# Will this change to a Trainium2 kernel pass its check?

The kernel runs 3 model parts in a row (fastc, vitl, phimoe) on the 8 cores of one Trainium2 chip. It is written with Tile and Bass and kept as a source tree under src/, which a build step joins into one file. The check builds it, runs it in the instruction-level simulator with the race detector on, and compares the outputs with a reference. The source before the change passes.

## The change

~~~diff
--- a/src/common/memory.py
+++ b/src/common/memory.py
@@ -80,7 +80,6 @@
     "vl_c": (2048, "enter", "enter"),
     "vl_rinv": (209536, "enter", "vattend"),
     "vl_up2": (12288, "enter", "enter"),
-    "ph_gb_rows": (27648, "enter", "keys"),
     "vl_b_up": (12544, "enter", "pattend"),
     "vl_PT0": (2048, "vattend", "vattend"),
     "vl_PT1": (6144, "vattend", "vattend"),
@@ -89,8 +88,6 @@
     "vl_xr": (24576, "enter", "project"),
     "vl_b_down": (35840, "vattend", "project"),
     "ph_cols": (210752, "keys", "pattend"),
-    "ph_gb": (210784, "keys", "pattend"),
-    "ph_own_rows": (211904, "keys", "leave"),
     "ident32": (210944, "keys", "pattend"),
     "ph_mask": (211456, "keys", "pattend"),
     "ph_tiles16": (211520, "keys", "keys"),
@@ -106,7 +103,7 @@
     "vl_n_xn0": (38016, "project", "project"),
     "vl_hT": (40096, "project", "pattend"),
     "ph_last_send": (59392, "project", "mlp"),
-    "vl_down3": (43008, "keys", "leave"),
+    "ph_wq": (43008, "keys", "pattend"),
     "ph_last_got": (28672, "project", "mlp"),
     "vl_hid0": (2048, "mlp", "leave"),
     "vl_hid1": (4096, "mlp", "leave"),
@@ -116,7 +113,6 @@
     "ph_last_hid": (60928, "mlp", "mlp"),
     "ph_share": (12800, "mlp", "pattend"),
     "ph_shares": (22528, "mlp", "pattend"),
-    "ph_y1T": (29184, "pattend", "leave"),
     "ph_xT": (15680, "pattend", "pattend"),
     "ph_c": (15936, "pattend", "pattend"),
     "ph_sq": (16448, "pattend", "pattend"),
@@ -125,6 +121,7 @@
     "ph_cn": (16768, "pattend", "pattend"),
     "ph_scaled": (17280, "pattend", "pattend"),
     "ph_hT": (18304, "pattend", "pattend"),
+    "ph_res": (18816, "pattend", "leave"),
     "ph_raw": (18944, "pattend", "pattend"),
     "ph_qk": (19104, "pattend", "pattend"),
     "ph_vT": (19264, "pattend", "pattend"),
@@ -139,7 +136,7 @@
     "ph_mix": (22176, "pattend", "leave"),
     "ph_mix_all": (26624, "pattend", "leave"),
     "ph_mixT": (13376, "leave", "leave"),
-    "ph_y2_all": (22528, "leave", "leave"),
+    "ph_y2_all": (27648, "leave", "leave"),
 }
 def verify(sizes):
     index = STAGES.index
--- a/src/common/stream.py
+++ b/src/common/stream.py
@@ -24,7 +24,8 @@
     def place(self, name, slot, inner, k, n):
         return self.m.arena.on(name, [128, k, n], BF16, RING_AT + (slot % RING) * SLOT + inner)
     def add_at(self, name, slot, offset, src, group=None):
-        t = self.m.arena.on(name, [128, src.shape[0] // 128, src.shape[1]], BF16, offset)
+        shape = [128, src.shape[0] // 128, src.shape[1]]
+        t = self.m.arena.at(name, shape, BF16) if offset is None else self.m.arena.on(name, shape, BF16, offset)
         self.load(name, slot, t, [(t[:, :, :], src.rearrange("(k p) n -> p k n", p=128))], group)
         return t
     def load(self, name, slot, tensor, moves, group=None):
--- a/src/phimoe/attend.py
+++ b/src/phimoe/attend.py
@@ -18,7 +18,7 @@
     s_new = dve.did(nc.vector.tensor_tensor(h.s_new[:, :], ps, h.mask[:, :], ALU.add))
     dve.wait(pe.did(last))
     sT = dve.did(nc.vector.tensor_copy(out=h.sT[:, :, :], in_=by_key.rearrange("p t h b -> p t (h b)")))
-    own.down(4)
+    own.down(2)
     pe.wait(sT)
     for t in range(2):
         last = nc.tensor.transpose(m.arena.bank(6)[0:64, 256 + t * 128 : 384 + t * 128], h.sT[:, t, :], h.ident32[:, :])
@@ -46,7 +46,7 @@
     dve.wait(pe.did(nc.tensor.transpose(ps[0:OWN, 128:192], h.Pn[:, 256:272], m.const.ident[0:64, 0:64])))
     dve.did(nc.vector.tensor_copy(out=h.PT_new[:, :], in_=ps[0:OWN, 128:192]))
     t = dve.did(nc.vector.tensor_copy(out=h.PT[:, :, :].rearrange("p t c -> p (t c)"), in_=ps[:, 0:128]))
-    own.down(4)
+    own.down(2)
     out = m.arena.bank(6)[:, 0:64]
     cols, weights = out.rearrange("p (h b) -> p h b", b=OWN), h.PT[:, :, :].rearrange("p t (h b) -> p t h b", b=OWN)
     pe.wait(v_new, t)
@@ -61,11 +61,11 @@
         own.begin(done)
         qk, v_new = qkv(m, h, own, rows(m, h, own))
         Pn = softmax(m, h, *scores(m, h, own, qk, v_new))
-        own.down(18)
+        own.down(9)
         made = mix(m, h, own, Pn, v_new)
         done.at(m.pe.now(), m.const.ident, h.shares, h.avg, h.ones, h.diag, h.xT, h.sq, h.hT, h.wq, h.wk, h.wv, h.rot, h.raw, h.qk, h.keys, h.sT, h.ident32,
                 h.Pn, h.vT, h.v_new, h.PT, h.PT_new, h.values, m.arena.pairs[3])
-        done.at(made, h.xT, h.c, h.sq, h.y1T, h.root, h.diag, h.ident32, h.cn, h.gb, h.scaled, h.hT, h.raw, h.qk, h.sT, h.s_new, h.mask, h.stats,
+        done.at(made, h.xT, h.c, h.sq, h.res, h.root, h.diag, h.ident32, h.cn, h.cols.cols, h.scaled, h.hT, h.raw, h.qk, h.sT, h.s_new, h.mask, h.stats,
                 h.P, h.Pn, h.PT, h.PT_new, h.mix, m.arena.pairs[3])
         done.act = [h.vT, h.v_new, h.P, h.s_new, h.stats, m.const.half, m.arena.pairs[3]]
         done.pool = [h.root, m.const.half]
--- a/src/phimoe/leave.py
+++ b/src/phimoe/leave.py
@@ -11,13 +11,13 @@
     nc, pe, act = m.nc, m.pe, m.act
     ps = m.arena.bank(6)[0:ROWS, 0:256]
     with section(m, "ph_leave") as done:
-        for k in range(8):
-            nc.tensor.matmul(ps[:, k:256:8], lhsT=h.y1T[:, k, :], rhs=h.own_rows[:, :], start=k == 0, stop=False)
+        for j in range(2):
+            nc.tensor.matmul(ps[:, 128 * j : 128 * j + 128], lhsT=h.res[:, j, :], rhs=m.const.ident[:, :], start=j == 0, stop=False)
         for k in range(16):
             t = nc.tensor.matmul(ps, lhsT=h.mixT[:, k, :], rhs=h.wo[:, k, :], start=False, stop=k == 15)
         act.wait(pe.did(t))
         act.did(nc.scalar.copy(out=h.y2_all[:, 0, :], in_=ps))
-        done.pe = [h.y1T, h.own_rows, h.mixT, h.wo, m.arena.pairs[3]]
+        done.pe = [h.res, h.mixT, h.wo, m.const.ident, m.arena.pairs[3]]
         done.act = [h.y2_all, m.arena.pairs[3]]
 def mix_to_all(h):
     return to_all(h.mix_all[:, :, :], h.mix[:, :], "R p f -> S p R f")
--- a/src/phimoe/prepare.py
+++ b/src/phimoe/prepare.py
@@ -12,19 +12,13 @@
         dve.did(g.memset(h.ones[:, :], 1.0))
         for j in range(4):
             self.tiles = dve.did(g.tensor_copy(out=h.tiles16[:, j, :], in_=c.ident[0:OWN, 0:OWN]))
-        dve.did(g.tensor_copy(out=h.own_rows[:, :], in_=c.ident[:, m.ds((m.pid_dve & 3) * 32, 32)]))
-        ps = m.arena.bank16(4)[:, 64:96].rearrange("p (k r) -> p k r", r=4)
-        for k in range(8):
-            last = nc.tensor.transpose(ps[:, k, :], h.gb_rows[:, k:1024:8], c.ident[0:4, 0:4])
-        dve.wait(m.pe.did(last))
-        self.gb = dve.did(g.tensor_copy(out=h.gb[:, :, :], in_=ps))
         dve.wait(h.cols.turn(m, 5))
         dve.wait(dve.did(g.tensor_scalar(h.rot[:, :], c.ident[:, :], cos, None, ALU.mult)))
         dve.did(g.tensor_scalar(h.rot[0:64, 64:128], c.ident[0:64, 0:64], sin[0:64, :], None, ALU.mult))
         dve.did(g.tensor_scalar(h.rot[64:128, 0:64], c.minus[64:128, 64:128], sin[64:128, :], None, ALU.mult))
     def mask(self, m, h):
         nc, pe, dve, ps = m.nc, m.pe, m.dve, m.arena.bank(4)[0:64, 0:OWN]
-        pe.wait(self.tiles, self.gb)
+        pe.wait(self.tiles)
         dve.wait(pe.did(nc.tensor.matmul(ps, lhsT=h.tiles16[:, :, :].rearrange("b h c -> b (h c)"), rhs=m.const.ident[0:OWN, 0:OWN], start=True, stop=True)))
         dve.did(nc.vector.tensor_scalar(h.mask[:, :], ps, 1.0, 1e30, ALU.subtract, ALU.mult))
 def turn_keys(m, h, blocks):
@@ -42,7 +36,7 @@
 def prepare(m, h):
     with section(m, "ph_prepare") as done:
         Constants(m, h).mask(m, h)
-        done.pe = [h.cols.rows, h.gb_rows, h.tiles16, m.const.ident, m.arena.pairs[2]]
-        done.dve = [h.ones, h.gb, h.own_rows, h.cols.cols, h.mask, h.rot, h.tiles16, m.const.ident, m.const.minus, m.arena.pairs[2]]
+        done.pe = [h.cols.rows, h.tiles16, m.const.ident, m.arena.pairs[2]]
+        done.dve = [h.ones, h.cols.cols, h.mask, h.rot, h.tiles16, m.const.ident, m.const.minus, m.arena.pairs[2]]
         done.pool = [h.ident32, h.avg, h.root, m.const.ident]
 
--- a/src/phimoe/qkv.py
+++ b/src/phimoe/qkv.py
@@ -17,7 +17,7 @@
     raw = dve.did(nc.vector.tensor_copy(out=h.raw[:, :, :].rearrange("p h b -> p (h b)"), in_=raw_ps))
     act.wait(ready[1])
     vT = act.did(nc.scalar.copy(out=h.vT[:, :], in_=v_ps))
-    own.down(6)
+    own.down(3)
     turned = m.arena.bank(6)[:, 336 : 336 + 5 * OWN]
     pe.wait(raw)
     dve.wait(pe.did(nc.tensor.matmul(turned, lhsT=h.rot[:, :], rhs=h.raw[:, :, :], start=True, stop=True)))
@@ -26,6 +26,6 @@
     pe.wait(vT)
     act.wait(pe.did(nc.tensor.transpose(pv, h.vT[:, :], m.const.ident[:, :])))
     v_new = act.did(nc.scalar.copy(out=h.v_new[:, :], in_=pv))
-    own.down(4)
+    own.down(2)
     return qk, v_new
 
--- a/src/phimoe/rows.py
+++ b/src/phimoe/rows.py
@@ -21,7 +21,7 @@
     by_row = lambda x: x.unsqueeze(1).to_broadcast(one)
     dve.wait(dve.did(nc.vector.tensor_tensor(h.c[:, :, :], h.xT[:, :, :], by_row(mean), ALU.subtract)))
     squares = dve.did(nc.vector.tensor_tensor(h.sq[:, :, :], h.c[:, :, :], h.c[:, :, :], ALU.mult))
-    dve.did(nc.vector.tensor_copy(out=h.y1T[:, :, :], in_=y1))
+    dve.did(nc.vector.tensor_copy(out=h.res[:, :, :], in_=y1[:, m.ds((m.pid_dve & 3) * 2, 2), :]))
     own.up(2)
     var = m.arena.bank(7)[0:OWN, 32:33]
     pe.wait(squares)
@@ -32,14 +32,14 @@
     dve.wait(pool.did(nc.gpsimd.tensor_tensor(h.root[:, 1:2], h.root[:, 0:1], m.const.half[:, 0:1], ALU.pow)))
     diag = dve.did(nc.vector.tensor_scalar(h.diag[:, :], h.ident32[0:OWN, 0:OWN], h.root[0:OWN, 1:2], None, ALU.mult))
     own.up(1)
-    own.down(6)
+    own.down(3)
     roots = m.arena.bank(7)[:, 64 : 64 + OWN]
     pe.wait(diag)
     dve.wait(pe.did(nc.tensor.matmul(roots, lhsT=h.ones[:, :], rhs=h.diag[:, :], start=True, stop=True)))
     dve.wait(dve.did(nc.vector.tensor_tensor(h.cn[:, :, :], h.c[:, :, :], by_row(roots), ALU.mult)))
-    gain, bias = (h.gb[:, :, 2 * j : 2 * j + 2].rearrange("p k c -> p c k").unsqueeze(3).to_broadcast(wide) for j in range(2))
+    gain, bias = (h.cols.cols[:, 16 * j : 16 * j + 16].rearrange("p (c k) -> p c k", c=2).unsqueeze(3).to_broadcast(wide) for j in range(2))
     dve.wait(dve.did(nc.vector.tensor_tensor(h.scaled[:, :, :, :], h.cn[:, :, :].unsqueeze(1).to_broadcast(wide), gain, ALU.mult)))
     t = dve.did(nc.vector.tensor_tensor(h.hT[:, :, :, :], h.scaled[:, :, :, :], bias, ALU.add))
-    own.down(14)
+    own.down(6)
     return t
 
--- a/src/phimoe/state.py
+++ b/src/phimoe/state.py
@@ -6,9 +6,7 @@
 class Phimoe:
     def __init__(self, m, stream):
         at, i = m.arena.at, m.ins
-        self.cols = Columns(m, "ph", [], spare=2)
-        self.gb_rows, self.gb = at("ph_gb_rows", [4, 1024], BF16), at("ph_gb", [128, 8, 4], F32)
-        self.own_rows = at("ph_own_rows", [128, 32], BF16)
+        self.cols = Columns(m, "ph", [(k, i["phimoe_" + k]) for k in ("g_a", "b_a")], spare=2)
         self.ident32 = at("ident32", [128, 128], F32)
         self.mask = at("ph_mask", [64, OWN], F32)
         self.tiles16 = at("ph_tiles16", [OWN, 4, OWN], BF16)
@@ -29,7 +27,7 @@
         self.diag = at("ph_diag", [OWN, OWN], F32)
         self.ones = at("ph_ones", [OWN, 128], F32)
         self.cn = at("ph_cn", [128, 8, OWN], F32)
-        self.y1T = at("ph_y1T", [128, 8, ROWS], BF16)
+        self.res = at("ph_res", [128, 2, ROWS], BF16)
         self.scaled = at("ph_scaled", [128, 2, 8, OWN], F32)
         self.hT = at("ph_hT", [128, 2, 8, OWN], BF16)
         self.raw = at("ph_raw", [128, 5, OWN], BF16)
@@ -47,20 +45,13 @@
         self.mix_all = at("ph_mix_all", [128, 8, 64], BF16)
         self.mixT = at("ph_mixT", [128, 16, ROWS], BF16)
         self.y2_all = at("ph_y2_all", [ROWS, 8, 256], BF16)
-        self.wq, self.wk, self.wv = (self.weight(m, stream, k, s, b, i["phimoe_w_" + k]) for k, s, b in (("q", 16, 7 * SLOT), ("k", 17, 0), ("v", 17, 4096)))
-        self.wo = stream.add_at("ph_wo", 18, RING_AT + 8192, i["phimoe_w_o"])
-    @staticmethod
-    def weight(m, stream, k, slot, inner, src):
-        t = m.arena.on("ph_w" + k, [128, 16, src.shape[1]], BF16, RING_AT + inner)
-        stream.load("ph_w" + k, slot, t, [(t[:, :, :].rearrange("p (c k) n -> p c (k n)", c=2), src.rearrange("(c p k) n -> p c (k n)", p=128, k=8))], "q" if k == "q" else "kv")
-        return t
+        self.wq = stream.add_at("ph_wq", 16, None, i["phimoe_w_q"])
+        self.wk, self.wv, self.wo = (stream.add_at("ph_w" + c, s, RING_AT + b, i["phimoe_w_" + c], "kv") for c, s, b in (("k", 17, 0), ("v", 17, 4096), ("o", 18, 8192)))
     def load_small(self, batch, m):
         q, i, r = m.nc.sync, m.ins, self.cols.n - 2
         table = m.nc.inline_tensor(m.np.array([[r == 7] for r in range(8)], dtype="float32"), name="ph_last_core")
         batch.load(q, self.flag, (self.flag[:, :], table[m.ds(m.pid, 1), :].to_broadcast([128, 1])))
         self.cols.load(batch, q, [(self.cols.rows[r + j : r + j + 1, c : c + 64], i[k]) for j, k in enumerate(("phimoe_cos", "phimoe_sin")) for c in (0, 64)])
-    def load_late(self, batch, q, ins):
-        batch.load(q, self.gb_rows, *[(self.gb_rows[2 * j : 2 * j + 2, :], ins["phimoe_" + k].rearrange("(c n) -> c n", c=2)) for j, k in enumerate(("g_a", "b_a"))])
     def load(self, m, done):
         for t, k in ((self.keys, "phimoe_k_past"), (self.values, "phimoe_v_past")):
             batch = Batch(m, done, k)
--- a/src/schedule.py
+++ b/src/schedule.py
@@ -57,14 +57,14 @@
     with opened(m, outs, 2, "aside") as cc:
         cc.point_to_point(m, plan, outs)
     stream.start(7, 13, 14)
-    v.load_late(m, h)
+    v.load_late(m)
     with opened(m, [v.mix_got[:, :, :]], 1) as cc:
         vl_attend.attend(m, v)
         cc.send(vl_attend.to_owners(v))
     store_rows(m, f, y0_all)
     prepare(m, h)
     turn_keys(m, h, (2, 3))
-    stream.start(15, behind=(v.mix_got,))
+    stream.start(16, behind=(v.mix_got,))
     own = Own(m, v)
     with opened(m, [h.last_got[:, :, :]], 1, "last") as cc:
         project(m, v, h, own)
@@ -72,23 +72,22 @@
     with opened(m, [h.shares[:, :, :]], 1) as cc:
         last_mlp(m, v, h, own)
         cc.send(shares_to_all(h))
-    stream.start(17, behind=(h.last_got,))
-    stream.start(16, 18, behind=(h.shares,))
+    stream.start(17, 15, 18, behind=(h.shares,))
     return own
 def phimoe(m, v, h, own):
     y1, y2 = [(t[:, :, :], t[:, 0, :]) for t in v.y1_all], (h.y2_all[:, :, :], h.y2_all[:, 0, :])
-    with opened(m, [out for out, _ in y1[:2]], 2, "aside") as cc:
+    with opened(m, [h.mix_all[:, :, :]], 1) as cc:
         ph_attend.attend(m, h, own)
-        cc.gather(m, *y1[:2])
-    with opened(m, [h.mix_all[:, :, :]], 1) as cc:
         cc.send(mix_to_all(h))
-    with opened(m, [*(out for out, _ in y1[2:]), y2[0]], len(PIECES) - 1, "aside") as cc:
+    with opened(m, [*(out for out, _ in y1), y2[0]], len(PIECES) + 1, "aside") as cc:
         rest(m, v, own, 32 - own.k)
-        cc.gather(m, y1[2])
+        cc.gather(m, y1[0])
         collect(m, h)
+        rest(m, v, own, 32)
+        cc.gather(m, y1[1])
         rest(m, v, own, 64)
         leave(m, h)
-        cc.gather(m, *y1[3:], y2)
+        cc.gather(m, *y1[2:], y2)
     for _ in on_core_0(m, SP):
         for (first, width, _), (out, _) in zip(PIECES, y1):
             m.nc.sync.dma_start(out=m.outs[1][:, first : first + width].rearrange("(r p) f -> p r f", p=128), in_=out)
--- a/src/vitl/config.py
+++ b/src/vitl/config.py
@@ -3,5 +3,5 @@
 OWN = 128
 EPS = 1e-5
 SLOPE = 1.702
-PIECES = ((0, 256, 4), (256, 256, 0), (512, 256, 2), (768, 128, 5), (896, 128, 4))
+PIECES = ((0, 512, 4), (512, 256, 0), (768, 128, 2), (896, 128, 5))
 
--- a/src/vitl/last.py
+++ b/src/vitl/last.py
@@ -16,7 +16,7 @@
         done.at(pe.now(), h.last_got, v.up[0])
         x = m.arena.bank(7)[:, 0:256]
         for k in range(8):
-            last = nc.tensor.transpose(x[:, ROWS * k : ROWS * k + ROWS], v.xb[rows, k:1024:8], h.ident32[rows, rows])
+            last = nc.tensor.transpose(x[:, ROWS * k : ROWS * k + ROWS], v.xb[rows, 128 * k : 128 * k + 128], h.ident32[rows, rows])
         dve.wait(pe.did(last))
         kept = dve.did(nc.vector.tensor_scalar(h.last_x[:, :], x, h.flag[:, 0:1], None, ALU.mult))
         own.up(1)
@@ -25,7 +25,7 @@
             pe.wait(hid)
             for k in range(8):
                 for j in range(4):
-                    last = nc.tensor.matmul(share[:, ROWS * k : ROWS * k + ROWS], lhsT=v.down[0][:, j, k:1024:8], rhs=h.last_hid[:, j, :], start=j == 0, stop=j == 3)
+                    last = nc.tensor.matmul(share[:, ROWS * k : ROWS * k + ROWS], lhsT=v.down[0][:, j, 128 * k : 128 * k + 128], rhs=h.last_hid[:, j, :], start=j == 0, stop=j == 3)
                     if k < 7 or j < 3:
                         yield
             ended.append(pe.did(last))
@@ -36,6 +36,5 @@
         done.at(hid, h.last_hid, v.b_up, m.arena.pairs[3])
         done.at(made, h.last_x, h.flag, h.share, m.arena.pairs[3])
         own.up(11)
-        own.down(28)
         own.end()
 
--- a/src/vitl/state.py
+++ b/src/vitl/state.py
@@ -40,8 +40,7 @@
                                             for j, k in enumerate("qkv") for h in range(2)])
         self.wo = stream.add("vl_wo", 7, 0, i["vitl_w_o"])
         up, down = (i["vitl_w_" + k].rearrange("(k p) n -> p k n", p=128) for k in ("up", "down"))
-        self.up = [stream.place(f"vl_up{j}", 8 + j, 0, 8, 1024) for j in range(4)]
-        self.down = [stream.place(f"vl_down{j}", 12 + j, 0, 8, 1024) for j in range(3)] + [at("vl_down3", [128, 8, 1024], BF16)]
+        self.up, self.down = ([stream.place(f"vl_{n}{j}", s + j, 0, 8, 1024) for j in range(4)] for n, s in (("up", 8), ("down", 12)))
         for j in range(4):
             parts = [(0, m.pid, 4), (4, (m.pid & 6) + ((m.pid + 1) & 1), 4)] if j == 0 else [(0, ((m.pid & 6) + 2 * j) & 6, 8)]
             stream.load(f"vl_up{j}", 8 + j, self.up[j], [(self.up[j][:, :, 128 * t : 128 * (t + n)], up[:, :, m.ds(u * 512, 128 * n)]) for t, u, n in parts])
@@ -53,12 +52,11 @@
         rows = lambda k, h: ins[f"vitl_{k}_a"][512 * h : 512 * h + 512].rearrange("(p k) -> p k", k=4)
         batch.load(q, self.gb16, *[(self.gb16[:, j, 4 * h : 4 * h + 4], rows(k, h)) for j, k in enumerate("gb") for h in range(2)])
         batch.load(q, self.bv, (self.bv[:, :], ins["vitl_b_v"].unsqueeze(0)))
-    def load_late(self, m, h):
+    def load_late(self, m):
         q, i = m.nc.sync, m.ins
         with section(m, "vl_load_late") as done:
             batch = Batch(m, done, "late")
             batch.load(q, self.b_o, (self.b_o[0:1, :], i["vitl_b_o"].unsqueeze(0)))
             batch.load(q, self.b_down, (self.b_down[:, :], i["vitl_b_down"].unsqueeze(0).to_broadcast([128, 1024])))
-            h.load_late(batch, q, i)
             batch.end()
 
~~~

## Review

The diff moves ph_wq and ph_y2_all in the arena, adds ph_res, reorders stream starts and changes own.down counts. src/common/memory.py holds the placement table the diff edits. Which offset and stage interval does each name have in the second half of that table, and what does its verify function check?

~~~text
$ cat -n src/common/memory.py | sed -n '72,151p'
72	    "vl_kT": (47104, "ffn2", "vattend"),
73	    "vl_cols": (209152, "ffn2", "project"),
74	    "vl_gain": (209920, "ffn2", "ffn2"),
75	    "vl_bv2": (210240, "ffn2", "enter"),
76	    "fc_cT0": (16064, "out", "enter"),
77	    "fc_cT1": (16704, "out", "enter"),
78	    "fc_y01": (41984, "out", "vattend"),
79	    "vl_bias": (209952, "out", "enter"),
80	    "vl_c": (2048, "enter", "enter"),
81	    "vl_rinv": (209536, "enter", "vattend"),
82	    "vl_up2": (12288, "enter", "enter"),
83	    "ph_gb_rows": (27648, "enter", "keys"),
84	    "vl_b_up": (12544, "enter", "pattend"),
85	    "vl_PT0": (2048, "vattend", "vattend"),
86	    "vl_PT1": (6144, "vattend", "vattend"),
87	    "vl_mix_send": (18432, "vattend", "project"),
88	    "vl_mix_got": (20480, "vattend", "mlp"),
89	    "vl_xr": (24576, "enter", "project"),
90	    "vl_b_down": (35840, "vattend", "project"),
91	    "ph_cols": (210752, "keys", "pattend"),
92	    "ph_gb": (210784, "keys", "pattend"),
93	    "ph_own_rows": (211904, "keys", "leave"),
94	    "ident32": (210944, "keys", "pattend"),
95	    "ph_mask": (211456, "keys", "pattend"),
96	    "ph_tiles16": (211520, "keys", "keys"),
97	    "ph_rot": (211648, "keys", "pattend"),
98	    "ph_avg": (14912, "keys", "pattend"),
99	    "ph_ones": (15168, "keys", "pattend"),
100	    "vl_mixT": (22528, "project", "project"),
101	    "vl_xb": (31744, "project", "leave"),
102	    "vl_n_stats": (37888, "project", "project"),
103	    "vl_n_mv": (27648, "project", "project"),
104	    "vl_n_rstd": (27680, "project", "project"),
105	    "vl_shift": (27712, "project", "project"),
106	    "vl_n_xn0": (38016, "project", "project"),
107	    "vl_hT": (40096, "project", "pattend"),
108	    "ph_last_send": (59392, "project", "mlp"),
109	    "vl_down3": (43008, "keys", "leave"),
110	    "ph_last_got": (28672, "project", "mlp"),
111	    "vl_hid0": (2048, "mlp", "leave"),
112	    "vl_hid1": (4096, "mlp", "leave"),
113	    "vl_hid2": (6144, "mlp", "leave"),
114	    "vl_hid3": (8192, "mlp", "leave"),
115	    "ph_last_x": (59904, "mlp", "mlp"),
116	    "ph_last_hid": (60928, "mlp", "mlp"),
117	    "ph_share": (12800, "mlp", "pattend"),
118	    "ph_shares": (22528, "mlp", "pattend"),
119	    "ph_y1T": (29184, "pattend", "leave"),
120	    "ph_xT": (15680, "pattend", "pattend"),
121	    "ph_c": (15936, "pattend", "pattend"),
122	    "ph_sq": (16448, "pattend", "pattend"),
123	    "ph_diag": (16704, "pattend", "pattend"),
124	    "ph_root": (13312, "keys", "pattend"),
125	    "ph_cn": (16768, "pattend", "pattend"),
126	    "ph_scaled": (17280, "pattend", "pattend"),
127	    "ph_hT": (18304, "pattend", "pattend"),
128	    "ph_raw": (18944, "pattend", "pattend"),
129	    "ph_qk": (19104, "pattend", "pattend"),
130	    "ph_vT": (19264, "pattend", "pattend"),
131	    "ph_v_new": (19296, "pattend", "pattend"),
132	    "ph_sT": (19552, "pattend", "pattend"),
133	    "ph_s_new": (20064, "pattend", "pattend"),
134	    "ph_P": (20128, "pattend", "pattend"),
135	    "ph_Pn": (21216, "pattend", "pattend"),
136	    "ph_PT": (21760, "pattend", "pattend"),
137	    "ph_PT_new": (22016, "pattend", "pattend"),
138	    "ph_stats": (22144, "pattend", "pattend"),
139	    "ph_mix": (22176, "pattend", "leave"),
140	    "ph_mix_all": (26624, "pattend", "leave"),
141	    "ph_mixT": (13376, "leave", "leave"),
142	    "ph_y2_all": (22528, "leave", "leave"),
143	}
144	def verify(sizes):
145	    index = STAGES.index
146	    spans = [(name, at, at + sizes[name], index(held[i]), index(held[i + 1])) for name, (at, *held) in PLAN.items() for i in range(0, len(held), 2)]
147	    for i, (name, lo, hi, first, last) in enumerate(spans):
148	        assert hi <= RING_AT or lo >= FIXED_AT + SLOT and hi <= SLAB, name
149	        for other, lo2, hi2, first2, last2 in spans[i + 1 :]:
150	            apart = hi <= lo2 or hi2 <= lo or last < first2 or last2 < first
151	            assert apart, f"{name} and {other} want the same bytes at the same time"
~~~

The diff edits add_at in src/common/stream.py. How do start, load, groups and the behind argument order the weight loads?

~~~text
$ cat -n src/common/stream.py | sed -n '1,60p'
1	from src.common.engines import section, whole
2	from src.common.memory import RING, RING_AT, SLOT
3	from src.common.names import BF16
4	def hold(m, tensors):
5	    if tensors:
6	        m.nc.sync.keepalive_nop([m.nc.sync.lower_ap(whole(t)) for t in tensors])
7	class Batch:
8	    def __init__(self, m, done, name):
9	        self.done, self.sem, self.count, self.tensors = done, m.tc.alloc_semaphore("in_" + name), 0, []
10	    def load(self, queue, tensor, *moves):
11	        for out, src in moves:
12	            queue.dma_start(out=out, in_=src).then_inc(self.sem, 16)
13	        self.count += 16 * len(moves)
14	        self.tensors.append(tensor)
15	    def end(self):
16	        self.done.more[(self.sem, self.count)] = self.tensors
17	class Stream:
18	    def __init__(self, m):
19	        self.m, self.loads, self.sems = m, {}, {}
20	    def add(self, name, slot, inner, src, group=None):
21	        t = self.place(name, slot, inner, src.shape[0] // 128, src.shape[1])
22	        self.load(name, slot, t, [(t[:, :, :], src.rearrange("(k p) n -> p k n", p=128))], group)
23	        return t
24	    def place(self, name, slot, inner, k, n):
25	        return self.m.arena.on(name, [128, k, n], BF16, RING_AT + (slot % RING) * SLOT + inner)
26	    def add_at(self, name, slot, offset, src, group=None):
27	        t = self.m.arena.on(name, [128, src.shape[0] // 128, src.shape[1]], BF16, offset)
28	        self.load(name, slot, t, [(t[:, :, :], src.rearrange("(k p) n -> p k n", p=128))], group)
29	        return t
30	    def load(self, name, slot, tensor, moves, group=None):
31	        self.loads.setdefault(slot, []).append((group or name, tensor, moves))
32	    def start(self, *slots, behind=()):
33	        with section(self.m, "load") as done:
34	            hold(self.m, behind)
35	            self.emit(done, *slots)
36	            next(iter(done.more.values())).extend(behind)
37	    def emit(self, done, *slots, first=None):
38	        for s in slots:
39	            groups = {}
40	            for group, tensor, moves in self.loads.pop(s):
41	                groups.setdefault(group, []).append((tensor, moves))
42	            for n, (group, loads) in enumerate(groups.items()):
43	                if first is not None and n >= first:
44	                    self.loads.setdefault(s, []).extend((group, *load) for load in loads)
45	                    continue
46	                sem, count = self.sem(s, group), 0
47	                for tensor, moves in loads:
48	                    for out, src in moves:
49	                        self.m.nc.sync.dma_start(out=out, in_=src).then_inc(sem, 16)
50	                        count += 16
51	                done.more[(sem, count)] = [tensor for tensor, _ in loads]
52	    def sem(self, slot, group):
53	        place, groups = slot % RING, self.sems.setdefault(slot % RING, {})
54	        names = groups.setdefault(slot, [])
55	        if group not in names:
56	            names.append(group)
57	        n = names.index(group)
58	        if (place, n) not in self.sems:
59	            self.sems[place, n] = self.m.tc.alloc_semaphore(f"in_{place}_{n}")
60	        return self.sems[place, n]
~~~

The diff puts ph_wq at 43008 for keys to pattend and ph_res at 18816, directly below ph_raw at 18944, and gives the new order of slots 16, 17, 15, 18. Which entries of the first half of memory.py lie in 43008 to 59392, and what are STAGES, RING and SLOT?

~~~text
$ cat -n src/common/memory.py | sed -n '1,71p'
1	STAGES = ("start", "ffn1", "heads", "attend", "conv", "ffn2", "out",
2	          "enter", "vattend", "keys", "project", "mlp",
3	          "pattend", "leave")
4	SLAB = 212_000
5	RING_AT, SLOT, RING = 61_440, 16_384, 8
6	FIXED_AT = RING_AT + RING * SLOT
7	PLAN = {
8	    "ident": (0, "start", "leave"),
9	    "minus": (256, "start", "keys"),
10	    "pick": (512, "start", "project"),
11	    "half": (1856, "start", "pattend"),
12	    "fc_early_rows": (2048, "start", "ffn1"),
13	    "fc_up_rows_f1": (6144, "start", "ffn1"),
14	    "fc_up_rows_f2": (7168, "start", "ffn1"),
15	    "fc_taps_rows": (3072, "start", "heads"),
16	    "fc_rows": (2432, "start", "heads"),
17	    "fc_bias_rows": (4096, "start", "ffn2"),
18	    "fc_angles": (9216, "start", "ffn1"),
19	    "fc_mix_got": (16000, "start", "conv"),
20	    "fc_n_stats": (18048, "start", "out"),
21	    "fc_n_mv": (18112, "start", "out"),
22	    "fc_n_rstd": (18144, "start", "out"),
23	    "fc_n_xn0": (18176, "start", "out"),
24	    "fc_n_xn1": (19200, "start", "out"),
25	    "fc_mask": (32704, "start", "conv"),
26	    "fc_xin0": (32768, "start", "ffn1"),
27	    "fc_xin1": (33792, "start", "ffn1"),
28	    "fc_rinv": (60896, "start", "attend"),
29	    "tops": (210976, "start", "vattend"),
30	    "fc_early_cols": (2304, "ffn1", "ffn1"),
31	    "fc_b_ups_f1": (2880, "ffn1", "ffn1"),
32	    "fc_b_ups_f2": (2944, "ffn1", "ffn2"),
33	    "fc_cols": (2688, "ffn1", "ffn2"),
34	    "fc_taps_cols": (3328, "ffn1", "heads"),
35	    "fc_trig": (8192, "ffn1", "ffn1"),
36	    "fc_x": (9856, "ffn1", "out"),
37	    "fc_hT": (20224, "ffn1", "ffn2"),
38	    "fc_diag": (21568, "ffn1", "conv"),
39	    "fc_trigT": (30784, "ffn1", "heads"),
40	    "fc_rot": (31424, "ffn1", "heads"),
41	    "fc_hid": (34816, "ffn1", "ffn1", "ffn2", "ffn2"),
42	    "fc_wqk": (40960, "ffn1", "heads"),
43	    "fc_qT": (53760, "ffn1", "attend"),
44	    "fc_kT": (56352, "ffn1", "attend"),
45	    "fc_V": (58912, "ffn1", "attend"),
46	    "fc_raw": (13952, "heads", "heads"),
47	    "fc_straight": (35328, "heads", "heads"),
48	    "fc_turned": (36608, "heads", "heads"),
49	    "fc_qk": (49152, "heads", "attend"),
50	    "fc_v0": (51712, "heads", "attend"),
51	    "fc_v1": (52736, "heads", "attend"),
52	    "fc_mix_send": (13952, "attend", "conv"),
53	    "fc_PT0": (32768, "attend", "attend"),
54	    "fc_PT1": (36224, "attend", "attend"),
55	    "fc_rest": (60256, "attend", "attend"),
56	    "fc_part": (60768, "attend", "attend"),
57	    "fc_bc_g_out": (6144, "conv", "out"),
58	    "fc_bc_b_out": (7168, "conv", "out"),
59	    "fc_gate": (32768, "conv", "conv"),
60	    "fc_u": (35456, "conv", "conv"),
61	    "vl_c_all0": (51200, "conv", "enter"),
62	    "vl_c_all1": (56320, "conv", "enter"),
63	    "vl_rows": (208896, "conv", "ffn2"),
64	    "vl_bv": (209984, "conv", "out"),
65	    "vl_gb16": (209408, "conv", "out"),
66	    "ph_rows": (210496, "conv", "keys"),
67	    "ph_flag": (209440, "conv", "mlp"),
68	    "vl_V": (13952, "ffn2", "vattend"),
69	    "vl_b_o": (25600, "ffn2", "project"),
70	    "fc_y00": (40960, "ffn2", "vattend"),
71	    "vl_qT": (43008, "ffn2", "vattend"),
~~~

stream.py shows that a semaphore is shared by place, that is slot modulo RING, and by group number, and that start passes its behind tensors to keepalive_nop. How does src/vitl/mlp.py walk the down pieces, what do own.down, own.up and rest count, and which tiles does the end hand over?

~~~text
$ cat -n src/vitl/mlp.py | sed -n '1,53p'
1	from src.common.engines import Banks, section
2	from src.common.names import ACT, ALU
3	from src.common.norms import in_turn
4	from src.vitl.config import PIECES, SLOPE
5	class Own:
6	    def __init__(self, m, v):
7	        self.m, self.v, self.t, self.piece, self.k = m, v, 0, 0, 0
8	    def begin(self, done, banks=(0, 1, 2, 3)):
9	        self.done, self.banks, self.made, self.used = done, Banks(self.m, banks), {}, {}
10	    def end(self):
11	        for tick, tensor in self.used.values():
12	            self.done.at(tick, tensor)
13	    def use(self, tick, *tensors):
14	        for t in tensors:
15	            self.used[tick[0], id(t)] = tick, t
16	    def up(self, n, hT={}, between=iter(())):
17	        m, v, nc = self.m, self.v, self.m.nc
18	        for t in range(self.t, self.t + n):
19	            b, w = self.banks.take(), v.up[t // 8]
20	            ps = m.arena.bank(b)[:, 0:128]
21	            for i, k in enumerate(in_turn(8)):
22	                m.pe.wait(hT.get(k))
23	                next(between, None)
24	                last = nc.tensor.matmul(ps, lhsT=w[:, k, t % 8 * 128 : t % 8 * 128 + 128], rhs=v.hT[:, k, :], start=i == 0, stop=i == 7)
25	            ready = m.pe.did(last)
26	            m.act.wait(ready)
27	            self.made[t] = m.act.did(nc.scalar.activation(out=v.hid[t // 8][:, t % 8, :], in_=ps, func=ACT.Silu, scale=SLOPE, bias=v.b_up[:, t : t + 1]))
28	            self.banks.give(b, self.made[t])
29	            self.use(ready, w, v.hT, m.arena.pairs[b // 2])
30	            self.use(self.made[t], v.hid[t // 8], v.b_up, m.arena.pairs[b // 2])
31	        self.t += n
32	    def down(self, n):
33	        m, v, nc = self.m, self.v, self.m.nc
34	        for i in range(n):
35	            (first, width, b), k = PIECES[self.piece], self.k
36	            ps, pair = m.arena.bank(b)[:, 0:width], m.arena.pairs[b // 2]
37	            m.pe.wait(self.made.get(k), None if k else self.banks.free.get(b))
38	            last = nc.tensor.matmul(ps, lhsT=v.hid[k // 8][:, k % 8, :], rhs=v.down[k // 8][:, k % 8, first : first + width], start=k == 0, stop=k == 31)
39	            self.k = (k + 1) % 32
40	            if k % 8 == 7 or i == n - 1:
41	                ready = m.pe.did(last)
42	                self.use(ready, v.hid[k // 8], v.down[k // 8], pair)
43	            if k == 31:
44	                m.dve.wait(ready)
45	                y1 = v.y1_all[self.piece]
46	                made = m.dve.did(nc.vector.scalar_tensor_tensor(y1[:, 0, :], ps, 1 / SLOPE, v.xb[:, first : first + width], ALU.mult, ALU.add))
47	                self.use(made, y1, v.xb, pair)
48	                self.piece += 1
49	def rest(m, v, own, n):
50	    with section(m, "vl_rest") as done:
51	        own.begin(done)
52	        own.down(n)
53	        own.end()
~~~

The sections collect done entries with at, act, pe, dve, pool and more. How does src/common/engines.py turn these into entries of tiles and semaphores?

~~~text
$ cat -n src/common/engines.py | sed -n '1,51p'
1	from contextlib import contextmanager
2	class Line:
3	    def __init__(self, sem, engine):
4	        self.engine, self.sem, self.n, self.seen = engine, sem, 0, {}
5	    def did(self, ins):
6	        ins.then_inc(self.sem, 1)
7	        self.n += 1
8	        return self, self.n
9	    def wait(self, *ticks):
10	        for tick in ticks:
11	            if tick is None:
12	                continue
13	            line, n = tick
14	            if self.seen.get(line, 0) < n:
15	                self.engine.wait_ge(line.sem, n)
16	                self.seen[line] = n
17	    def now(self):
18	        return self, self.n
19	class Done:
20	    def __init__(self):
21	        self.pe, self.act, self.dve, self.pool, self.more = [], [], [], [], {}
22	    def at(self, tick, *tensors):
23	        line, n = tick
24	        self.more.setdefault((line.sem, n), []).extend(tensors)
25	@contextmanager
26	def section(m, name):
27	    lines = {"pe": m.pe, "act": m.act, "dve": m.dve, "pool": m.pool}
28	    for line in lines.values():
29	        line.n, line.seen = 0, {}
30	    done, table = Done(), {}
31	    with m.tc.tile_critical(name=name, done=table):
32	        yield done
33	        for key, line in lines.items():
34	            tensors = getattr(done, key)
35	            assert line.n > 0 or not tensors, (name, key)
36	            if line.n:
37	                table.setdefault((line.sem, line.n), []).extend(whole(t) for t in tensors)
38	        for key, tensors in done.more.items():
39	            table.setdefault(key, []).extend(whole(t) for t in tensors)
40	def whole(t):
41	    return t[(slice(None),) * len(t.shape)]
42	class Banks:
43	    def __init__(self, m, banks):
44	        self.m, self.banks, self.turn, self.free = m, banks, 0, {}
45	    def take(self):
46	        b = self.banks[self.turn % len(self.banks)]
47	        self.turn += 1
48	        self.m.pe.wait(self.free.get(b))
49	        return b
50	    def give(self, b, tick):
51	        self.free[b] = tick
~~~

The diff replaces the transposed gain rows with Columns of g_a and b_a, with spare=2. How does src/common/columns.py lay out rows, what are n and turn, and which tile sizes follow for ph_cols?

~~~text
$ cat -n src/common/columns.py | sed -n '1,30p'
1	from src.common.names import BF16, F32
2	class Columns:
3	    def __init__(self, m, name, vectors, spare=0):
4	        self.at, rows = {}, 0
5	        for key, v in vectors:
6	            self.at[key] = rows
7	            rows += v.shape[0] // 128
8	        rows += spare
9	        assert rows <= 128
10	        self.name, self.vectors, self.n = name, vectors, rows
11	        self.rows = m.arena.at(name + "_rows", [128, 128], BF16)
12	        self.cols = m.arena.at(name + "_cols", [128, rows], F32)
13	    def load(self, batch, queue, more=()):
14	        batch.load(queue, self.rows, *[(self.rows[self.at[k] : self.at[k] + v.shape[0] // 128, :], v.rearrange("(k p) -> k p", p=128)) for k, v in self.vectors], *more)
15	    def turn(self, m, bank, scaled=(), line=None):
16	        out = m.arena.bank16(bank)[:, 0 : self.n]
17	        t = m.pe.did(m.nc.tensor.transpose(out, self.rows[0 : self.n, :], m.const.ident[0 : self.n, 0 : self.n]))
18	        if line is m.act:
19	            m.act.wait(t)
20	            return m.act.did(m.nc.scalar.copy(out=self.cols[:, :], in_=out))
21	        m.dve.wait(t)
22	        t = m.dve.did(m.nc.vector.tensor_copy(out=self.cols[:, :], in_=out))
23	        for key, k, n, factor in scaled:
24	            m.dve.wait(t)
25	            c = self.cols[:, self.at[key] + k : self.at[key] + k + n]
26	            t = m.dve.did(m.nc.vector.tensor_scalar(c, c, factor, None, m.alu.mult))
27	        return t
28	    def __call__(self, key, k=0):
29	        c = self.at[key] + k
30	        return self.cols[:, c : c + 1]
~~~

memory.py gives RING 8 and SLOT 16384, so by stream.py slots 8 and 16 share place 0 and slots 7 and 15 place 7, and the diff now starts slot 16 before project. columns.py keeps n rows with the two spare ones last, and the diff raises n from 2 to 34. Which src lines read v.up, the wo tiles, v.down, h.wq, and own.up or own.down, so that the readers of up0 and of the other shared slots are known, and does src/phimoe/prepare.py take cos and sin from the last two columns or from fixed columns?

~~~text
$ grep -rnE '\.up\[|v\.up\b|\.wo\b|\.down\[|h\.w[qkvo]\b|own\.(up|down)|k:1024:8|\.gb\b|own_rows|y1T|gb_rows|h\.cols' src
src/vitl/last.py:12:                last = nc.tensor.matmul(ps[j], lhsT=v.up[0][:, k, 128 * j : 128 * j + 128], rhs=h.last_got[:, k, :], start=k == 0, stop=k == 7)
src/vitl/last.py:16:        done.at(pe.now(), h.last_got, v.up[0])
src/vitl/last.py:19:            last = nc.tensor.transpose(x[:, ROWS * k : ROWS * k + ROWS], v.xb[rows, k:1024:8], h.ident32[rows, rows])
src/vitl/last.py:22:        own.up(1)
src/vitl/last.py:28:                    last = nc.tensor.matmul(share[:, ROWS * k : ROWS * k + ROWS], lhsT=v.down[0][:, j, k:1024:8], rhs=h.last_hid[:, j, :], start=j == 0, stop=j == 3)
src/vitl/last.py:32:        own.up(4, between=second())
src/vitl/last.py:35:        done.at(ended[0], v.xb, h.ident32, v.down[0], h.last_hid, m.arena.pairs[3])
src/vitl/last.py:38:        own.up(11)
src/vitl/last.py:39:        own.down(28)
src/vitl/mlp.py:19:            b, w = self.banks.take(), v.up[t // 8]
src/vitl/mlp.py:38:            last = nc.tensor.matmul(ps, lhsT=v.hid[k // 8][:, k % 8, :], rhs=v.down[k // 8][:, k % 8, first : first + width], start=k == 0, stop=k == 31)
src/vitl/mlp.py:42:                self.use(ready, v.hid[k // 8], v.down[k // 8], pair)
src/vitl/mlp.py:52:        own.down(n)
src/vitl/project.py:29:            last = nc.tensor.matmul(ps, lhsT=v.mixT[:, k, :], rhs=v.wo[:, k, cols], start=False, stop=n == 7)
src/vitl/project.py:37:        done.at(pe.now(), v.mix_got, v.b_o, v.xr, v.mixT, v.wo, *m.arena.pairs[1:3])
src/vitl/project.py:54:        own.up(12, dict(enumerate(ticks)))
src/vitl/state.py:41:        self.wo = stream.add("vl_wo", 7, 0, i["vitl_w_o"])
src/vitl/state.py:47:            stream.load(f"vl_up{j}", 8 + j, self.up[j], [(self.up[j][:, :, 128 * t : 128 * (t + n)], up[:, :, m.ds(u * 512, 128 * n)]) for t, u, n in parts])
src/vitl/state.py:48:            stream.load(f"vl_down{j}", 12 + j, self.down[j], [(self.down[j][:, t : t + n, :], down[:, m.ds(u * 4, n), :]) for t, u, n in parts])
src/common/memory.py:83:    "ph_gb_rows": (27648, "enter", "keys"),
src/common/memory.py:93:    "ph_own_rows": (211904, "keys", "leave"),
src/common/memory.py:119:    "ph_y1T": (29184, "pattend", "leave"),
src/phimoe/rows.py:15:    own.up(1)
src/phimoe/rows.py:24:    dve.did(nc.vector.tensor_copy(out=h.y1T[:, :, :], in_=y1))
src/phimoe/rows.py:25:    own.up(2)
src/phimoe/rows.py:34:    own.up(1)
src/phimoe/rows.py:35:    own.down(6)
src/phimoe/rows.py:40:    gain, bias = (h.gb[:, :, 2 * j : 2 * j + 2].rearrange("p k c -> p c k").unsqueeze(3).to_broadcast(wide) for j in range(2))
src/phimoe/rows.py:43:    own.down(14)
src/phimoe/state.py:10:        self.gb_rows, self.gb = at("ph_gb_rows", [4, 1024], BF16), at("ph_gb", [128, 8, 4], F32)
src/phimoe/state.py:11:        self.own_rows = at("ph_own_rows", [128, 32], BF16)
src/phimoe/state.py:32:        self.y1T = at("ph_y1T", [128, 8, ROWS], BF16)
src/phimoe/state.py:51:        self.wo = stream.add_at("ph_wo", 18, RING_AT + 8192, i["phimoe_w_o"])
src/phimoe/state.py:63:        batch.load(q, self.gb_rows, *[(self.gb_rows[2 * j : 2 * j + 2, :], ins["phimoe_" + k].rearrange("(c n) -> c n", c=2)) for j, k in enumerate(("g_a", "b_a"))])
src/phimoe/leave.py:15:            nc.tensor.matmul(ps[:, k:256:8], lhsT=h.y1T[:, k, :], rhs=h.own_rows[:, :], start=k == 0, stop=False)
src/phimoe/leave.py:17:            t = nc.tensor.matmul(ps, lhsT=h.mixT[:, k, :], rhs=h.wo[:, k, :], start=False, stop=k == 15)
src/phimoe/leave.py:20:        done.pe = [h.y1T, h.own_rows, h.mixT, h.wo, m.arena.pairs[3]]
src/phimoe/prepare.py:7:        g, r = nc.vector, h.cols.n - 2
src/phimoe/prepare.py:8:        cos, sin = h.cols.cols[:, r : r + 1], h.cols.cols[:, r + 1 : r + 2]
src/phimoe/prepare.py:15:        dve.did(g.tensor_copy(out=h.own_rows[:, :], in_=c.ident[:, m.ds((m.pid_dve & 3) * 32, 32)]))
(57 lines in all)
~~~

The diff slices y1 with a register on DVE and takes gain and bias from ph_cols. In src/phimoe/rows.py, what is y1, in which memory does it lie, and how do x, mean and hT follow the feature order?

~~~text
$ cat -n src/phimoe/rows.py | sed -n '1,44p'
1	from src.common.exchange import to_all
2	from src.common.names import ALU
3	from src.phimoe.config import EPS, OWN, ROWS
4	def shares_to_all(h):
5	    return to_all(h.shares[:, :, :], h.share[:, :], "R p f -> S p R f")
6	def rows(m, h, own):
7	    nc, pe, dve, pool = m.nc, m.pe, m.dve, m.pool
8	    half, wide, one = m.pid_dve & 1, [128, 2, 8, OWN], [128, 8, OWN]
9	    y1 = m.arena.bank(6)[:, 0:256]
10	    for r in range(8):
11	        last = nc.tensor.matmul(y1, lhsT=m.const.ident[:, :], rhs=h.shares[:, r, :], start=r == 0, stop=r == 7)
12	    y1 = y1.rearrange("p (k t) -> p k t", t=ROWS)
13	    dve.wait(pe.did(last))
14	    t = dve.did(nc.vector.tensor_copy(out=h.xT[:, :, :], in_=y1[:, :, m.ds(half * OWN, OWN)]))
15	    own.up(1)
16	    mean = m.arena.bank(7)[:, 0:OWN]
17	    pe.wait(t)
18	    for k in range(8):
19	        last = nc.tensor.matmul(mean, lhsT=h.avg[:, :], rhs=h.xT[:, k, :], start=k == 0, stop=k == 7)
20	    dve.wait(pe.did(last))
21	    by_row = lambda x: x.unsqueeze(1).to_broadcast(one)
22	    dve.wait(dve.did(nc.vector.tensor_tensor(h.c[:, :, :], h.xT[:, :, :], by_row(mean), ALU.subtract)))
23	    squares = dve.did(nc.vector.tensor_tensor(h.sq[:, :, :], h.c[:, :, :], h.c[:, :, :], ALU.mult))
24	    dve.did(nc.vector.tensor_copy(out=h.y1T[:, :, :], in_=y1))
25	    own.up(2)
26	    var = m.arena.bank(7)[0:OWN, 32:33]
27	    pe.wait(squares)
28	    for k in range(8):
29	        last = nc.tensor.matmul(var, lhsT=h.sq[:, k, :], rhs=h.avg[:, 0:1], start=k == 0, stop=k == 7)
30	    dve.wait(pe.did(last))
31	    pool.wait(dve.did(nc.vector.tensor_scalar(h.root[0:OWN, 0:1], var, EPS, None, ALU.add)))
32	    dve.wait(pool.did(nc.gpsimd.tensor_tensor(h.root[:, 1:2], h.root[:, 0:1], m.const.half[:, 0:1], ALU.pow)))
33	    diag = dve.did(nc.vector.tensor_scalar(h.diag[:, :], h.ident32[0:OWN, 0:OWN], h.root[0:OWN, 1:2], None, ALU.mult))
34	    own.up(1)
35	    own.down(6)
36	    roots = m.arena.bank(7)[:, 64 : 64 + OWN]
37	    pe.wait(diag)
38	    dve.wait(pe.did(nc.tensor.matmul(roots, lhsT=h.ones[:, :], rhs=h.diag[:, :], start=True, stop=True)))
39	    dve.wait(dve.did(nc.vector.tensor_tensor(h.cn[:, :, :], h.c[:, :, :], by_row(roots), ALU.mult)))
40	    gain, bias = (h.gb[:, :, 2 * j : 2 * j + 2].rearrange("p k c -> p c k").unsqueeze(3).to_broadcast(wide) for j in range(2))
41	    dve.wait(dve.did(nc.vector.tensor_tensor(h.scaled[:, :, :, :], h.cn[:, :, :].unsqueeze(1).to_broadcast(wide), gain, ALU.mult)))
42	    t = dve.did(nc.vector.tensor_tensor(h.hT[:, :, :, :], h.scaled[:, :, :, :], bias, ALU.add))
43	    own.down(14)
44	    return t
~~~

The diff has the weights regrouped as (k p) by add_at. Does src/phimoe/qkv.py index wq, wk and wv by the same flattened c and k that hT uses, and which PSUM banks does it share with the down pieces?

~~~text
$ cat -n src/phimoe/qkv.py | sed -n '1,30p'
1	from src.common.names import ACT
2	from src.phimoe.config import OWN
3	def qkv(m, h, own, ready):
4	    nc, pe, act, dve = m.nc, m.pe, m.act, m.dve
5	    hT = h.hT[:, :, :, :].rearrange("p c k t -> p (c k) t")
6	    pe.wait(ready)
7	    raw_ps, v_ps, ready = m.arena.bank(6)[:, 256 : 256 + 5 * OWN], m.arena.bank(7)[:, 32 : 32 + OWN], []
8	    for j in range(6):
9	        w, c = (h.wq, j * 128) if j < 4 else ((h.wk, h.wv)[j - 4], 0)
10	        ps = raw_ps[:, j * OWN : (j + 1) * OWN] if j < 5 else v_ps
11	        for k in range(16):
12	            t = nc.tensor.matmul(ps, lhsT=w[:, k, c : c + 128], rhs=hT[:, k, :], start=k == 0, stop=k == 15)
13	        if j > 3:
14	            ready.append(pe.did(t))
15	    act.did(nc.scalar.activation(out=h.stats[:, 7:8], in_=m.const.half[0:64, 0:1], func=ACT.Exp))
16	    dve.wait(ready[0])
17	    raw = dve.did(nc.vector.tensor_copy(out=h.raw[:, :, :].rearrange("p h b -> p (h b)"), in_=raw_ps))
18	    act.wait(ready[1])
19	    vT = act.did(nc.scalar.copy(out=h.vT[:, :], in_=v_ps))
20	    own.down(6)
21	    turned = m.arena.bank(6)[:, 336 : 336 + 5 * OWN]
22	    pe.wait(raw)
23	    dve.wait(pe.did(nc.tensor.matmul(turned, lhsT=h.rot[:, :], rhs=h.raw[:, :, :], start=True, stop=True)))
24	    qk = dve.did(nc.vector.tensor_copy(out=h.qk[:, :, :].rearrange("p h b -> p (h b)"), in_=turned))
25	    pv = m.arena.bank16(7)[0:OWN, 128:256]
26	    pe.wait(vT)
27	    act.wait(pe.did(nc.tensor.transpose(pv, h.vT[:, :], m.const.ident[:, :])))
28	    v_new = act.did(nc.scalar.copy(out=h.v_new[:, :], in_=pv))
29	    own.down(4)
30	    return qk, v_new
~~~

The diff edits the down counts and done lists of src/phimoe/attend.py. Which tiles does the section hand over, and at which ticks, once the down pieces of bank 4 are run inside it?

~~~text
$ cat -n src/phimoe/attend.py | sed -n '1,72p'
1	from src.common.engines import section
2	from src.common.names import ACT, ALU, AXIS_X
3	from src.phimoe.config import OWN, SCALE
4	from src.phimoe.qkv import qkv
5	from src.phimoe.rows import rows
6	def scores(m, h, own, qk, v_new):
7	    nc, pe, dve = m.nc, m.pe, m.dve
8	    q = h.qk[:, 0:4, :]
9	    pe.wait(qk)
10	    ps = m.arena.bank(6)[0:64, 128 : 128 + OWN]
11	    new = pe.did(nc.tensor.matmul(ps, lhsT=q.rearrange("p h b -> p (h b)"), rhs=h.qk[:, 4, :], start=True, stop=True))
12	    pe.wait(v_new)
13	    by_key = m.arena.bank(7)[:, 128:256].rearrange("p (t h b) -> p t h b", t=2, b=OWN)
14	    for b in range(OWN):
15	        for t in range(2):
16	            last = nc.tensor.matmul(by_key[:, t, :, b], lhsT=h.keys[:, b, t, :], rhs=q[:, :, b], start=True, stop=True)
17	    dve.wait(new)
18	    s_new = dve.did(nc.vector.tensor_tensor(h.s_new[:, :], ps, h.mask[:, :], ALU.add))
19	    dve.wait(pe.did(last))
20	    sT = dve.did(nc.vector.tensor_copy(out=h.sT[:, :, :], in_=by_key.rearrange("p t h b -> p t (h b)")))
21	    own.down(4)
22	    pe.wait(sT)
23	    for t in range(2):
24	        last = nc.tensor.transpose(m.arena.bank(6)[0:64, 256 + t * 128 : 384 + t * 128], h.sT[:, t, :], h.ident32[:, :])
25	    return pe.did(last), s_new
26	def softmax(m, h, rows, s_new):
27	    nc, act, dve, st = m.nc, m.act, m.dve, h.stats
28	    past = m.arena.bank(6)[0:64, 256:512]
29	    dve.wait(s_new)
30	    dve.did(nc.vector.tensor_reduce(out=st[:, 1:2], in_=h.s_new[:, :], axis=AXIS_X, op=ALU.max))
31	    dve.wait(rows)
32	    dve.wait(dve.did(nc.vector.tensor_reduce(out=st[:, 0:1], in_=past, axis=AXIS_X, op=ALU.max)))
33	    act.wait(dve.did(nc.vector.tensor_scalar(st[:, 2:3], st[:, 0:1], st[:, 1:2], -SCALE, ALU.max, ALU.mult)))
34	    act.did(nc.scalar.activation(out=h.P[:, 0:256], in_=past, func=ACT.Exp, scale=SCALE, bias=st[:, 2:3], accum_out=st[:, 3:4]))
35	    t = act.did(nc.scalar.activation(out=h.P[:, 256:272], in_=h.s_new[:, :], func=ACT.Exp, scale=SCALE, bias=st[:, 2:3], accum_out=st[:, 4:5]))
36	    dve.wait(t)
37	    dve.wait(dve.did(nc.vector.tensor_tensor(st[:, 5:6], st[:, 3:4], st[:, 4:5], ALU.add)))
38	    dve.wait(dve.did(nc.vector.reciprocal(st[:, 6:7], st[:, 5:6])))
39	    return dve.did(nc.vector.tensor_scalar(h.Pn[:, :], h.P[:, :], st[:, 6:7], None, ALU.mult))
40	def mix(m, h, own, Pn, v_new):
41	    nc, pe, act, dve = m.nc, m.pe, m.act, m.dve
42	    ps = m.arena.bank16(7)[:, 512:704]
43	    pe.wait(Pn, v_new)
44	    for t in range(2):
45	        nc.tensor.transpose(ps[:, t * 64 : t * 64 + 64], h.Pn[:, t * 128 : t * 128 + 128], m.const.ident[0:64, 0:64])
46	    dve.wait(pe.did(nc.tensor.transpose(ps[0:OWN, 128:192], h.Pn[:, 256:272], m.const.ident[0:64, 0:64])))
47	    dve.did(nc.vector.tensor_copy(out=h.PT_new[:, :], in_=ps[0:OWN, 128:192]))
48	    t = dve.did(nc.vector.tensor_copy(out=h.PT[:, :, :].rearrange("p t c -> p (t c)"), in_=ps[:, 0:128]))
49	    own.down(4)
50	    out = m.arena.bank(6)[:, 0:64]
51	    cols, weights = out.rearrange("p (h b) -> p h b", b=OWN), h.PT[:, :, :].rearrange("p t (h b) -> p t h b", b=OWN)
52	    pe.wait(v_new, t)
53	    nc.tensor.matmul(out, lhsT=h.v_new[:, :], rhs=h.PT_new[:, :], start=True, stop=False)
54	    for b in range(OWN):
55	        for t in range(2):
56	            last = nc.tensor.matmul(cols[:, :, b], lhsT=h.values[:, b, t, :], rhs=weights[:, t, :, b], start=False, stop=b == OWN - 1 and t == 1)
57	    dve.wait(pe.did(last))
58	    return dve.did(nc.vector.tensor_copy(out=h.mix[:, :], in_=out))
59	def attend(m, h, own):
60	    with section(m, "ph_attend") as done:
61	        own.begin(done)
62	        qk, v_new = qkv(m, h, own, rows(m, h, own))
63	        Pn = softmax(m, h, *scores(m, h, own, qk, v_new))
64	        own.down(18)
65	        made = mix(m, h, own, Pn, v_new)
66	        done.at(m.pe.now(), m.const.ident, h.shares, h.avg, h.ones, h.diag, h.xT, h.sq, h.hT, h.wq, h.wk, h.wv, h.rot, h.raw, h.qk, h.keys, h.sT, h.ident32,
67	                h.Pn, h.vT, h.v_new, h.PT, h.PT_new, h.values, m.arena.pairs[3])
68	        done.at(made, h.xT, h.c, h.sq, h.y1T, h.root, h.diag, h.ident32, h.cn, h.gb, h.scaled, h.hT, h.raw, h.qk, h.sT, h.s_new, h.mask, h.stats,
69	                h.P, h.Pn, h.PT, h.PT_new, h.mix, m.arena.pairs[3])
70	        done.act = [h.vT, h.v_new, h.P, h.s_new, h.stats, m.const.half, m.arena.pairs[3]]
71	        done.pool = [h.root, m.const.half]
72	        own.end()
~~~

project.py runs 12 ups and last.py 16, so the 4 of rows.py make 32 with downs 3, 6, 3, 2, 2, 9 and 2 in attend. Which docs lines speak of done= semaphores reused by two sections, of start flags in PSUM, and of keepalive_nop?

~~~text
$ grep -rnE 'done=|reus.*semaphore|semaphore.*reus|start=True|keepalive_nop|pending.zero' docs
(library or docs, not printed)
~~~

The grep pointed to docs/trainium-docs/programming-models/02-tile.md from line 118. How does Tile order sections that share a done= semaphore, as slots 8 and 16 now do before project, and what must done= list?

~~~text
$ cat -n docs/trainium-docs/programming-models/02-tile.md | sed -n '116,174p'
(library or docs, not printed)
~~~

02-tile.md said that an increment waits for the previous section's count and that accesses to tensors which alloc_sbuf_tensor_at put on shared bytes under different names are ordered at section edges, so slot 16 on the semaphore of slot 8 is ordered. With memory, feature order, counts and waits worked through on printed lines, does the changed kernel pass its check?

## Verdict

1. Altered: feature order k*128+p instead of p*8+k, ph_wq, down3 and y2_all placement, load order, down counts, PIECES, one gather block.
2. Values: last.py, g_a/b_a columns, hT and add_at weights all use the new order; prepare.py takes cos at n-2 and sin at n-1. In leave, res holds 256*(pid&3)+128*j+p and the identity restores it.
3. Memory: ph_wq fills 43008 to 59392, where ph_last_send starts; vl_qT and vl_kT end at vattend. ph_res ends at ph_raw's 18944; ph_cols ends at 210888, below 210944; y2_all ends at 31744, where vl_xb starts.
4. Weightiest risk: slot 16 starts before project on up0's semaphore, and down3 overwrites vl_wo. With done=, Tile makes a body's own increment of a listed semaphore wait for the count of the section before, and orders accesses to such differently named tensors on shared bytes at section edges; project hands over wo.
5. Counts: ups 12+16+4=32; attend downs 3+6+3+2+2+9+2=27, rest 5, 32, 64, so 4 pieces. Bank 4 stays open across sections, and apart from the down pieces run by own.down no attend line printed uses it. The lost waits leave no reuse of banks 6 and 7 open: each rewrite of banks 6 and 7 follows the DVE or ACT tick of the last read or a later one.
6. Start flag: in leave the j=0 matmul alone has start=True and j=1 writes other columns of that bank without it, as the k=0 matmul alone had it before the change.

Forecast: passes.

## The check

~~~text
tile_stack_fastc_vitl_phimoe.py: 39 modules, 1988 lines
Relative error of output 0 in the simulator: 3.701e-03
Relative error of output 1 in the simulator: 4.550e-03
Relative error of output 2 in the simulator: 5.666e-03
1 passed
~~~

## What the pass rests on

The check answered that the changed kernel passes, with relative errors 3.701e-03, 4.550e-03 and 5.666e-03. The diff moves the tile vl_down3, whose load was on slot 15 already, to the ring place of that slot, which is that of vl_wo. If slot 15 is started before project, as in the old schedule, does project read overwritten bytes of vl_wo?

Slots 7 and 15 share ring place 7, so vl_down3 now lies on the bytes of vl_wo, which add_mix reads in project. The change keeps vl_wo whole by starting slot 15 after project, next to slot 17. Started with slot 16 ahead of project, the load of vl_down3 waits for earlier accesses to vl_wo, which are its load alone in that order, and project then waits for vl_down3 at the section edge. Its matmuls should read bytes last written through vl_down3: a bad read rather than a race or a deadlock.

~~~diff
--- a/src/schedule.py
+++ b/src/schedule.py
@@ -64,7 +64,7 @@
     store_rows(m, f, y0_all)
     prepare(m, h)
     turn_keys(m, h, (2, 3))
-    stream.start(16, behind=(v.mix_got,))
+    stream.start(16, 15, behind=(v.mix_got,))
     own = Own(m, v)
     with opened(m, [h.last_got[:, :, :]], 1, "last") as cc:
         project(m, v, h, own)
@@ -72,7 +72,7 @@
     with opened(m, [h.shares[:, :, :]], 1) as cc:
         last_mlp(m, v, h, own)
         cc.send(shares_to_all(h))
-    stream.start(17, 15, 18, behind=(h.shares,))
+    stream.start(17, 18, behind=(h.shares,))
     return own
 def phimoe(m, v, h, own):
     y1, y2 = [(t[:, :, :], t[:, 0, :]) for t in v.y1_all], (h.y2_all[:, :, :], h.y2_all[:, 0, :])
~~~

A bad read is likely: the build should succeed, and in the simulator a PE matmul of src/vitl/project.py line 29 should read vl_wo where vl_down3 was written, likely reported as potentially conflicting with vl_down3.

~~~text
tile_stack_fastc_vitl_phimoe.py: 39 modules, 1988 lines
E   concourse.bass_interp.WorkerFailure: Worker process crashed during simulation: 1 (exit code 1), 2 (exit code 1), 3 (exit code 1), 4 (exit code 1), 5 (exit code 1), 6 (exit code 1), 7 (exit code 1), 8 (exit code 1)
E   Worker 1 raised RuntimeError: Attempt to read data for sbuf tensor timed_kernel/vl_wo_209 (id: 118) accessed memory that's potentially conflicting with
E     - timed_kernel/vl_down3_217 (debug: Some(OpDebugInfo(OpDebugInfoData { op_name: None, tensorizer_id: None, filename: Some("tile_stack_fastc_vitl_phimoe.py"), lineno: Some(179), bass_funcname: Some("common_arena__Arena.on"), kernel_name: Some("test_tile_stack_fastc_vitl_phimoe:timed_kernel"), 
E    [len(self.mem_ids) = 173]
E   caused by RuntimeError: in instruction I-3699: OpDebugInfo(OpDebugInfoData { op_name: None, tensorizer_id: None, filename: Some("tile_stack_fastc_vitl_phimoe.py"), lineno: Some(1513), bass_funcname: Some("vitl_project__add_mix"), kernel_name: Some("test_tile_stack_fastc_vitl_phimoe:timed_kernel"), 
E   (The other workers' errors are in this exception's `raised`, and on stderr.)
1 failed
~~~

## Why

The change moves the tile vl_down3, still loaded by slot 15, from 43008 to that slot's ring place in src/vitl/state.py; with RING 8 this is also slot 7's place, so it holds the bytes of vl_wo. In src/schedule.py slot 15 now starts after project, whose add_mix reads vl_wo, and that version passed. With slot 15 moved ahead of project beside slot 16, worker 1's read of vl_wo in add_mix was reported as potentially conflicting with vl_down3. The runs do not isolate the early start of ph_wq, the new feature order, the down counts or the merged gathers.

In the two passing versions the load onto vl_wo's bytes (ph_wq before the change, vl_down3 after it) was started after project; with vl_down3 loaded onto those bytes ahead of project, the check failed on a bad read.

Read before the verdict: src/common/memory.py:72-151, src/common/stream.py:1-60, src/common/memory.py:1-71, src/vitl/mlp.py:1-53, src/common/engines.py:1-51, src/common/columns.py:1-30, src/phimoe/rows.py:1-44, src/phimoe/qkv.py:1-30, src/phimoe/attend.py:1-72, docs/trainium-docs/programming-models/02-tile.md:116-174.
